# Will this change to a Trainium2 kernel pass its check?

The kernel runs 3 model parts in a row (mamba780, stable3, mt5d) on the 8 cores of one Trainium2 chip. It is written with Tile and Bass and kept as a source tree under src/, which a build step joins into one file. The check builds it, runs it in the instruction-level simulator with the race detector on, and compares the outputs with a reference. The source before the change passes.

## The change

~~~diff
--- a/src/mamba780/intake.py
+++ b/src/mamba780/intake.py
@@ -7,13 +7,14 @@
 def load(kit):
     nc, ins, m = kit.nc, kit.ins, {}
     rows = lambda name: ins["mamba780_" + name][:, :].rearrange("(p k) n -> p k n", k=KD)
-    m["x"] = kit.stream.fetch("m.x", [128, D], ins["mamba780_x"][:, :], BF16)
-    m["w_z"] = kit.stream.fetch("m.w_z", [128, KD, MINE], rows("w_z"), BF16)
+    m["x"] = kit.sbuf("m.x", [128, D], BF16)
+    nc.scalar.dma_start(out=m["x"][:], in_=ins["mamba780_x"][:, :])
     pid = kit.pid = nc.sync.partition_id()
+    m["w_val"] = kit.stream.fetch("m.w_val", [128, KD, MINE], rows("w_u")[:, :, ds(pid * MINE, MINE)], BF16)
     m["taps_rows"] = kit.sbuf("m.taps", [TAPS, 640], BF16)
     taps = ins["mamba780_taps"]
     kit.stream.load(m["taps_rows"], (m["taps_rows"][:, :MINE], taps[:, ds(pid * MINE, MINE)]), (m["taps_rows"][:, MINE:], taps[:, 3072:]))
-    m["w_val"] = kit.stream.fetch("m.w_val", [128, KD, MINE], rows("w_u")[:, :, ds(pid * MINE, MINE)], BF16)
+    m["w_z"] = kit.stream.fetch("m.w_z", [128, KD, MINE], rows("w_z"), BF16)
     m["g_a"] = small(kit, "g_a", KD, 0, BF16)
     nc.scalar.dma_start(out=m["g_a"][:], in_=ins["mamba780_g_a"][:].rearrange("(p k) -> p k", k=KD))
     m["w_dt"] = kit.sbuf("m.w_dt", [128, KD, H], BF16)
--- a/src/mt5d/ffn.py
+++ b/src/mt5d/ffn.py
@@ -17,9 +17,9 @@
     nc.vector.tensor_tensor(out=g1[:], in0=ps[:, 2:, :], in1=roots, op=ALU.mult)
     d["hid"] = kit.sbuf("d.hid", [128, 2, T], BF16)
     nc.vector.scalar_tensor_tensor(out=d["hid"][:], in0=g3[:], scalar=0.5, in1=g1[:], op0=ALU.mult, op1=ALU.mult)
-def send_hidden(kit, d):
+def send_hidden(kit, d, *more):
     d["every"] = kit.sbuf("d.all", [128, 8, 2 * T], BF16)
-    gather(kit, (d["every"][:], d["hid"][:].rearrange("p i t -> p (i t)"), "R p c -> S p R c"))
+    gather(kit, (d["every"][:], d["hid"][:].rearrange("p i t -> p (i t)"), "R p c -> S p R c"), *more)
 def down(kit, d):
     every = d["every"]
     ps = kit.bank(1, "d_down", [T, OUT])
--- a/src/mt5d/memory.py
+++ b/src/mt5d/memory.py
@@ -21,7 +21,7 @@
 def values(kit, d, r):
     if r == 0:
         d["vm"] = kit.sbuf("d.vm", [128, RT, MINE], BF16)
-    ps = kit.bank((3, 6, 7)[r % 3], f"vm_ps{r}", [128, MINE])
+    ps = kit.bank(2 + r % 2, f"vm_ps{r}", [128, MINE])
     over_k(kit, ps[:], [d["memT"][:, k, 128 * r : 128 * r + 128] for k in range(KD)], [d["w_cv"][:, k, :] for k in range(KD)])
     (kit.nc.vector.tensor_copy if r % 2 else kit.nc.scalar.copy)(d["vm"][:, r, :], ps[:])
 
--- a/src/schedule.py
+++ b/src/schedule.py
@@ -9,9 +9,7 @@
 def start(kit, m, s):
     m.update(intake.load(kit))
     intake.load_out(kit, m)
-    loads.pieces(kit, s, "k", 0, 1)
-    loads.projection(kit, s, "q")
-    loads.pieces(kit, s, "k", 1, 2)
+    loads.pieces(kit, s, "k", 0, 2)
 def mamba780(kit, m, s, d, y0):
     qkv.window(kit, s, 0)
     warm_bank(kit, 2, 12)
@@ -22,14 +20,14 @@
     intake.steps_row(kit, m)
     project.steps(kit, m)
     decay.steps(kit, m)
-    project.gates(kit, m)
+    project.channels(kit, m, project.LINKS, 2)
     intake.taps(kit, m)
-    project.channels(kit, m, project.LINKS, 2)
+    project.channels(kit, m, project.VALUES, 3)
     project.tapped(kit, m, project.LINKS, 2)
     decay.decays(kit, m)
+    decay.fades(kit, m)
+    project.gates(kit, m)
     project.gated(kit, m)
-    decay.fades(kit, m)
-    project.channels(kit, m, project.VALUES, 3)
     intake.scalars(kit, m)
     decay.links(kit, m)
     project.tapped(kit, m, project.VALUES, 3)
@@ -49,7 +47,7 @@
     keys.units(kit, s, 8, 16, banks=WIDE)
 def stable3(kit, s, d, y0):
     kit.stream.hold(norm.normed(kit, s, y0))
-    for name in "kv":
+    for name in "qkv":
         loads.projection(kit, s, name)
     loads.pieces(kit, s, "k", 4, 12)
     norm.residual(kit, s, y0)
@@ -61,10 +59,11 @@
     qkv.project(kit, s, "v")
     qkv.fresh(kit, s)
     attention(kit, s, d, y0)
-    warm_bank(kit, 4, 20)
+    warm_bank(kit, 4, 6)
     stable_out.output(kit, s, 0)
     gather(kit, stable_out.send_y(kit, s, 0))
-    stable_out.output(kit, s, 1)
+    memory.keys(kit, d, 0)
+    memory.keys(kit, d, 1)
 def attention(kit, s, d, y0):
     for name in ("S", "G", "P", "pn", "dg"):
         s[name] = {}
@@ -74,8 +73,6 @@
     scores.softmax(kit, s, 0)
     keys.units(kit, s, 20, 32)
     loads.pieces(kit, s, "v", 0, 4)
-    mt5d_loads.memory(kit, d)
-    mt5d_loads.heads(kit, d, "ck", "cv")
     loads.pieces(kit, s, "v", 4, 8)
     scores.scores(kit, s, 1)
     values.spread(kit, s, 0)
@@ -91,19 +88,17 @@
     values.summed(kit, s, 0)
     mt5d_loads.heads(kit, d, "q", "k", "v", "cq")
     mt5d_loads.hidden(kit, d)
+    mt5d_loads.memory(kit, d)
+    mt5d_loads.heads(kit, d, "ck", "cv")
     mt5d_loads.outward(kit, d, "o")
     mt5d_loads.outward(kit, d, "co")
     mt5d_loads.down(kit, d)
     out.store(kit, y0[:, :1536])
     values.spread(kit, s, 2)
-    memory.transposed(kit, d)
-    memory.keys(kit, d, 0)
-    memory.keys(kit, d, 1)
     values.summed(kit, s, 1)
-    for r in range(5):
-        memory.values(kit, d, r)
     values.summed(kit, s, 2)
     stable_out.gather_mix(kit, s)
+    memory.transposed(kit, d)
 def mt5d(kit, s, d):
     y1 = s["every0"][:].rearrange("p r c -> p (r c)")
     stream.turned(kit, d, y1, "g_a")
@@ -116,11 +111,12 @@
     warm_bank(kit, 1, 12)
     selfattn.softmax(kit, d)
     selfattn.mixed(kit, d)
-    stream.send_heads(kit, d, "d.all", stable_out.send_y(kit, s, 1))
-    warm_bank(kit, 2, 20)
+    stream.send_heads(kit, d, "d.all")
+    for r in range(5):
+        memory.values(kit, d, r)
+    warm_bank(kit, 4, 4)
     stream.add_heads(kit, d, d["w_o"])
-    for part in range(2):
-        stable_out.store(kit, s, part)
+    stable_out.store(kit, s, 0)
     warm_bank(kit, 2, 3)
     stream.turned(kit, d, stream.copied(kit, d), "g_c")
     stream.roots(kit, d, stream.halves(d))
@@ -129,7 +125,8 @@
     warm_bank(kit, 3, 2)
     cross.attend(kit, d)
     stream.send_heads(kit, d, "d.all2")
-    warm_bank(kit, 2, 20)
+    stable_out.output(kit, s, 1)
+    warm_bank(kit, 2, 6)
     stream.add_heads(kit, d, d["w_co"])
     warm_bank(kit, 2, 4)
     stream.turned(kit, d, stream.copied(kit, d), "g_m")
@@ -138,9 +135,10 @@
     ffn.project(kit, d)
     stream.roots_row(kit, d)
     ffn.hidden(kit, d)
-    ffn.send_hidden(kit, d)
-    warm_bank(kit, 2, 20)
+    ffn.send_hidden(kit, d, stable_out.send_y(kit, s, 1))
+    warm_bank(kit, 2, 14)
     ffn.down(kit, d)
+    stable_out.store(kit, s, 1)
     ffn.finish(kit, d)
 def run(kit):
     m, s, d = {}, {"raw_k": {}, "raw_v": {}, "kT": {}, "ps": {}, "win": {}}, {"w_down": {}}
~~~

## Review

The change reorders loads, moves projections between PSUM banks and moves the second stable output into mt5d. This read of src/schedule.py is to show the order of stages before the change, and which stage uses which bank around the moved calls.

~~~text
$ cat -n src/schedule.py | sed -n '1,80p'
1	from src.common.consts import late_consts
2	from src.common.exchange import gather
3	from src.common.matmul import warm_bank
4	from src.common.types import BF16, ORDERED
5	from src.mamba780 import decay, intake, mix, out, project
6	from src.mt5d import cross, ffn, loads as mt5d_loads, memory, selfattn, stream
7	from src.stable3 import keys, loads, norm, out as stable_out, qkv, scores, values
8	WIDE = (4, 5, 6, 7)
9	def start(kit, m, s):
10	    m.update(intake.load(kit))
11	    intake.load_out(kit, m)
12	    loads.pieces(kit, s, "k", 0, 1)
13	    loads.projection(kit, s, "q")
14	    loads.pieces(kit, s, "k", 1, 2)
15	def mamba780(kit, m, s, d, y0):
16	    qkv.window(kit, s, 0)
17	    warm_bank(kit, 2, 12)
18	    intake.normed(kit, m)
19	    loads.vectors(kit, s)
20	    mt5d_loads.gains(kit, d)
21	    warm_bank(kit, 6, 4)
22	    intake.steps_row(kit, m)
23	    project.steps(kit, m)
24	    decay.steps(kit, m)
25	    project.gates(kit, m)
26	    intake.taps(kit, m)
27	    project.channels(kit, m, project.LINKS, 2)
28	    project.tapped(kit, m, project.LINKS, 2)
29	    decay.decays(kit, m)
30	    project.gated(kit, m)
31	    decay.fades(kit, m)
32	    project.channels(kit, m, project.VALUES, 3)
33	    intake.scalars(kit, m)
34	    decay.links(kit, m)
35	    project.tapped(kit, m, project.VALUES, 3)
36	    decay.values(kit, m)
37	    mix.mixed(kit, m)
38	    out.gather_mix(kit, m)
39	    late_consts(kit)
40	    qkv.window(kit, s, 1)
41	    qkv.window(kit, s, 2)
42	    keys.units(kit, s, 0, 8, banks=WIDE)
43	    step = out.output(kit, m)
44	    kit.stream.hold(step)
45	    loads.pieces(kit, s, "k", 2, 4)
46	    out.gather_y(kit, m, y0)
47	    norm.scalars(kit, s)
48	    mt5d_loads.gain_columns(kit, d)
49	    keys.units(kit, s, 8, 16, banks=WIDE)
50	def stable3(kit, s, d, y0):
51	    kit.stream.hold(norm.normed(kit, s, y0))
52	    for name in "kv":
53	        loads.projection(kit, s, name)
54	    loads.pieces(kit, s, "k", 4, 12)
55	    norm.residual(kit, s, y0)
56	    qkv.project(kit, s, "q")
57	    qkv.turned(kit, s, "q")
58	    qkv.project(kit, s, "k")
59	    qkv.queries(kit, s)
60	    qkv.turned(kit, s, "k")
61	    qkv.project(kit, s, "v")
62	    qkv.fresh(kit, s)
63	    attention(kit, s, d, y0)
64	    warm_bank(kit, 4, 20)
65	    stable_out.output(kit, s, 0)
66	    gather(kit, stable_out.send_y(kit, s, 0))
67	    stable_out.output(kit, s, 1)
68	def attention(kit, s, d, y0):
69	    for name in ("S", "G", "P", "pn", "dg"):
70	        s[name] = {}
71	    s["mixT"] = kit.sbuf("s.mixT", [80, 4, 96], BF16)
72	    keys.units(kit, s, 16, 20)
73	    scores.scores(kit, s, 0)
74	    scores.softmax(kit, s, 0)
75	    keys.units(kit, s, 20, 32)
76	    loads.pieces(kit, s, "v", 0, 4)
77	    mt5d_loads.memory(kit, d)
78	    mt5d_loads.heads(kit, d, "ck", "cv")
79	    loads.pieces(kit, s, "v", 4, 8)
80	    scores.scores(kit, s, 1)
~~~

Lines 9 to 80 gave the order before the change: load q stands in start, stable output 1 ends stable3. This read is to show the remaining order of stages in src/schedule.py: where do the moved calls stand?

~~~text
$ cat -n src/schedule.py | sed -n '80,152p'
80	    scores.scores(kit, s, 1)
81	    values.spread(kit, s, 0)
82	    scores.softmax(kit, s, 1)
83	    keys.units(kit, s, 32, 40)
84	    values.spread(kit, s, 1)
85	    keys.units(kit, s, 40, 48)
86	    loads.pieces(kit, s, "v", 8, 12)
87	    for part in range(2):
88	        loads.out_weights(kit, s, part)
89	    scores.scores(kit, s, 2)
90	    scores.softmax(kit, s, 2)
91	    values.summed(kit, s, 0)
92	    mt5d_loads.heads(kit, d, "q", "k", "v", "cq")
93	    mt5d_loads.hidden(kit, d)
94	    mt5d_loads.outward(kit, d, "o")
95	    mt5d_loads.outward(kit, d, "co")
96	    mt5d_loads.down(kit, d)
97	    out.store(kit, y0[:, :1536])
98	    values.spread(kit, s, 2)
99	    memory.transposed(kit, d)
100	    memory.keys(kit, d, 0)
101	    memory.keys(kit, d, 1)
102	    values.summed(kit, s, 1)
103	    for r in range(5):
104	        memory.values(kit, d, r)
105	    values.summed(kit, s, 2)
106	    stable_out.gather_mix(kit, s)
107	def mt5d(kit, s, d):
108	    y1 = s["every0"][:].rearrange("p r c -> p (r c)")
109	    stream.turned(kit, d, y1, "g_a")
110	    stream.roots(kit, d, [y1[:, :384], y1[:, 384:]])
111	    warm_bank(kit, 4, 3)
112	    selfattn.project(kit, d)
113	    stream.roots_row(kit, d)
114	    stream.begin(kit, d, y1)
115	    selfattn.scores(kit, d)
116	    warm_bank(kit, 1, 12)
117	    selfattn.softmax(kit, d)
118	    selfattn.mixed(kit, d)
119	    stream.send_heads(kit, d, "d.all", stable_out.send_y(kit, s, 1))
120	    warm_bank(kit, 2, 20)
121	    stream.add_heads(kit, d, d["w_o"])
122	    for part in range(2):
123	        stable_out.store(kit, s, part)
124	    warm_bank(kit, 2, 3)
125	    stream.turned(kit, d, stream.copied(kit, d), "g_c")
126	    stream.roots(kit, d, stream.halves(d))
127	    warm_bank(kit, 3, 3)
128	    cross.queries(kit, d)
129	    warm_bank(kit, 3, 2)
130	    cross.attend(kit, d)
131	    stream.send_heads(kit, d, "d.all2")
132	    warm_bank(kit, 2, 20)
133	    stream.add_heads(kit, d, d["w_co"])
134	    warm_bank(kit, 2, 4)
135	    stream.turned(kit, d, stream.copied(kit, d), "g_m")
136	    stream.roots(kit, d, stream.halves(d))
137	    warm_bank(kit, 3, 3)
138	    ffn.project(kit, d)
139	    stream.roots_row(kit, d)
140	    ffn.hidden(kit, d)
141	    ffn.send_hidden(kit, d)
142	    warm_bank(kit, 2, 20)
143	    ffn.down(kit, d)
144	    ffn.finish(kit, d)
145	def run(kit):
146	    m, s, d = {}, {"raw_k": {}, "raw_v": {}, "kT": {}, "ps": {}, "win": {}}, {"w_down": {}}
147	    with kit.tc.manual_schedule(engines=ORDERED):
148	        start(kit, m, s)
149	        y0 = kit.sbuf("s.y0", [128, 2560], BF16)
150	        mamba780(kit, m, s, d, y0[:, :1536])
151	        stable3(kit, s, d, y0)
152	        mt5d(kit, s, d)
~~~

The schedule moves output 1, send_y 1 and store 1. This grep of src/stable3/out.py is to show which tiles and banks they read and write: what lives longer now?

~~~text
$ grep -rnE . src/stable3/out.py
1:from src.common.exchange import gather
2:from src.common.matmul import over_k
3:from src.common.types import ALU, BF16
4:from src.stable3.config import NEXT, REST, B, E, H
5:def gather_mix(kit, s):
6:    s["all"] = kit.sbuf("s.all", [E, 8, H, B], BF16)
7:    gather(kit, (s["all"][:].rearrange("e r h b -> e r (h b)"), s["mixT"][:].rearrange("e h b -> e (h b)"), "R p c -> S p R c"))
8:def output(kit, s, part):
9:    name, width, at = (("w_next", NEXT, 0), ("w_rest", REST, NEXT))[part]
10:    every, w = s["all"], s[name]
11:    ps = kit.bank(2 + part, f"y1_ps{part}", [B, width])
12:    last = over_k(kit, ps[:], [every[:, k // H, k % H, :] for k in range(32)], [w[:, k, :] for k in range(32)])
13:    y = s[f"y{part}"] = kit.sbuf(f"s.y{part}_", [B, width], BF16)
14:    kit.nc.vector.tensor_tensor(out=y[:], in0=ps[:], in1=s["res"][:, at : at + width], op=ALU.add)
15:    return last
16:def send_y(kit, s, part):
17:    s[f"every{part}"] = kit.sbuf(f"s.every{part}", [B, 8, (NEXT, REST)[part]], BF16)
18:    return s[f"every{part}"][:], s[f"y{part}"][:], "R p c -> S p R c"
19:def store(kit, s, part):
20:    lo, width = ((0, NEXT), (8 * NEXT, REST))[part]
21:    kit.nc.sync.dma_start(out=kit.outs[1][:, lo : lo + 8 * width], in_=s[f"every{part}"][:].rearrange("p r c -> p (r c)"))
~~~

This grep of the exchange file is to show how gather joins several payloads: what does a second payload share with the first?

~~~text
$ grep -rnE . src/common/exchange.py
1:ALL = [list(range(8))]
2:def gather(kit, *sends):
3:    with kit.tc.collective(replica_groups=ALL, shared_outs=[every for every, _, _ in sends], sems=len(sends)) as link:
4:        due = [link.remote_dma_broadcast_einops(every, mine, remote_sem=came, repeat=how) for came, (every, mine, how) in zip(link.sems, sends)]
5:        for came, inc, (every, _, _) in zip(link.sems, due, sends):
6:            link.wait_inc(came, inc, acquire=[every])
~~~

The read of the schedule placed send_heads at lines 119 and 131. This read is to show stream.py of mt5d: which banks and tiles do turned, send_heads and add_heads use between the moved calls?

~~~text
$ grep -rnE . src/mt5d/stream.py
1:from src.common.exchange import gather
2:from src.common.matmul import over_k, transposes, warm
3:from src.common.types import ACT, ALU, BF16, F32
4:from src.mt5d.config import EPS, KD, PAIRS, D, T
5:HALF = D // 2
6:def small(kit, name, width, at, dtype=F32):
7:    return kit.sbuf("d.small", [128, width], dtype, part=at)
8:def begin(kit, d, x):
9:    d["x"] = kit.bank(6, "d_stream", [T, 2, 512])[:, :, :HALF]
10:    for i in range(2):
11:        kit.nc.tensor.matmul(d["x"][:, i, :], lhsT=kit.consts.ident[:T, :T], rhs=x[:, HALF * i : HALF * i + HALF], start=True, stop=True)
12:def halves(d, cols=None):
13:    return [d["x"][:, i, :] for i in range(2)]
14:def turned(kit, d, x, gain):
15:    nc = kit.nc
16:    d["hT"] = kit.sbuf("d.hT", [128, KD, T], BF16)
17:    flat = kit.bank(0, "d_x_t", [128, KD, 128], BF16)
18:    cols = x.rearrange("t (p k) -> t k p", k=KD)
19:    d["hT_done"] = transposes(kit, flat[:, :, :], [cols[:, k, :] for k in range(KD)], kit.consts.ident)
20:    for k0, k1 in ((0, 3), (3, KD)):
21:        scale = d[gain][:, k0:k1].unsqueeze(2).to_broadcast([128, k1 - k0, T])
22:        nc.vector.tensor_tensor(out=d["hT"][:, k0:k1, :], in0=flat[:, k0:k1, :T], in1=scale, op=ALU.mult)
23:def roots(kit, d, parts):
24:    nc = kit.nc
25:    ms, rs = small(kit, "ms", 2, 96)[:T, :], small(kit, "rs", 1, 128)[:T, :]
26:    junk = kit.sbuf("d.junk", [T, HALF], BF16)
27:    for i, part in enumerate(parts):
28:        nc.scalar.activation(out=junk[:], in_=part, func=ACT.Square, scale=D**-0.5, accum_out=ms[:, i : i + 1])
29:    nc.gpsimd.tensor_scalar(out=rs, in0=ms[:, 0:1], scalar1=ms[:, 1:2], scalar2=EPS, op0=ALU.add, op1=ALU.add)
30:    nc.gpsimd.tensor_tensor(out=rs, in0=rs, in1=kit.consts.minus_half[:T, :], op=ALU.pow)
31:    d["rs"] = rs
32:def roots_row(kit, d):
33:    ps = kit.bank(5, "d_roots", [128, T])
34:    d["R"] = kit.sbuf("d.R", [128, T], F32)
35:    kit.nc.tensor.matmul(ps[:], lhsT=d["rs"].to_broadcast([T, 128]), rhs=kit.consts.ident32[:T, :T], start=True, stop=True)
36:    kit.nc.scalar.copy(d["R"][:], ps[:])
37:def copied(kit, d):
38:    x = kit.sbuf("d.xn", [T, D], BF16)
39:    for i, part in enumerate(halves(d)):
40:        kit.nc.vector.tensor_copy(x[:, HALF * i : HALF * i + HALF], part)
(71 lines in all)
~~~

The grep of mt5d stream.py stopped at line 40. This read is to show lines 41 to 71: how do send_heads and add_heads create d.all and d.all2, and on which banks?

~~~text
$ cat -n src/mt5d/stream.py | sed -n '41,71p'
41	    return x[:]
42	def head_rows(h):
43	    return slice(64 * (h % 2), 64 * (h % 2) + 64), h // 2
44	def across(kit, bank, w, right, width):
45	    ps = kit.bank(bank, f"across{bank}", [128, 2, width])
46	    for slot, (lo, n) in enumerate(((0, 128), (128, 64))):
47	        over_k(kit, ps[:n, slot, :], [w[:, k, lo : lo + n] for k in range(KD)], right)
48	    return ps
49	def split(kit, out, ps, scale=None):
50	    nc, width = kit.nc, ps.shape[2]
51	    if scale is None:
52	        nc.vector.tensor_copy(out[:, 0::2, :], ps[:64, :, :])
53	        nc.scalar.copy(out[:, 1, :], ps[64:, 0, :])
54	    else:
55	        nc.vector.tensor_tensor(out=out[:, 0::2, :], in0=ps[:64, :, :], in1=scale[:64, :].unsqueeze(1).to_broadcast([64, 2, width]), op=ALU.mult)
56	        nc.vector.tensor_tensor(out=out[:, 1, :], in0=ps[64:, 0, :], in1=scale[64:, :], op=ALU.mult)
57	def take(kit, d, out):
58	    d["mixT"] = kit.sbuf("d.mixT", [128, 2, T], BF16)
59	    kit.nc.gpsimd.memset(d["mixT"][64:, 1, :], 0.0)
60	    kit.nc.vector.tensor_copy(d["mixT"][:, 0, :], out[:, 0, :])
61	    kit.nc.scalar.copy(d["mixT"][:64, 1, :], out[:64, 1, :])
62	def send_heads(kit, d, place, *more):
63	    d["every"] = kit.sbuf(place, [128, 8, 2 * T], BF16)
64	    gather(kit, (d["every"][:], d["mixT"][:].rearrange("p s t -> p (s t)"), "R p c -> S p R c"), *more)
65	def add_heads(kit, d, w):
66	    every = d["every"]
67	    left = [every[:, 2 * i, :T] for i in range(PAIRS)] + [every[:64, 2 * i, T:] for i in range(PAIRS)]
68	    for half, out in enumerate(halves(d)):
69	        cols = slice(HALF * half, HALF * half + HALF)
70	        step = over_k(kit, out, left, [w[:, 0, i, cols] for i in range(PAIRS)] + [w[:64, 1, i, cols] for i in range(PAIRS)], first=False)
71	    return step
~~~

Output part 1 reads s.all, after the sends of both d.all and d.all2 in the new order. The code depends on what Tile promises for two tiles at one offset. This grep is to show which docs pages speak of overlapping, offset and release: where is the rule for a tile read after a later tile takes its bytes?

~~~text
$ grep -rnE '(overlap|releas|deadlock|offset=)' docs
(library or docs, not printed)
~~~

docs/trainium-docs/programming-models/02-tile.md line 48 begins the placement rule. This read is to show what happens to the older tile when it is still read after a newer overlapping tile is written: refusal, wait or stale read?

~~~text
$ cat -n docs/trainium-docs/programming-models/02-tile.md | sed -n '26,86p'
(library or docs, not printed)
~~~

This grep is to show where s.all, s.res and other late-lived names are made or used in src: does anything rebuild s["all"] before output 1?

~~~text
$ grep -rnE '("s\.all"|s\["all"\]|"d\.all|"s\.res"|s\["res"\]|every1|every\{part\}|stable_out|m\.all|"d\.small"|gain_rows|diag)' src
src/stable3/norm.py:21:    s["res"] = kit.sbuf("s.res", [B, MINE], BF16)
src/stable3/norm.py:22:    nc.gpsimd.dma_start(out=s["res"][:, :NEXT], in_=y0[ROWS:, ds(pid * NEXT, NEXT)])
src/stable3/norm.py:23:    nc.gpsimd.dma_start(out=s["res"][:, NEXT:], in_=y0[ROWS:, ds(pid * REST + 8 * NEXT, REST)])
src/stable3/plan.py:20:    "s.all": (ACTS, 6144),
src/stable3/plan.py:22:    "s.every1": (V2, 3584),
src/stable3/plan.py:31:    "s.diag0": (CONST + 3808, 256),
src/stable3/plan.py:32:    "s.diag1": (ACTS + 17472, 256),
src/stable3/plan.py:33:    "s.diag2": (ACTS + 23840, 256),
src/stable3/plan.py:36:    "s.res": (_A + 11776, 640),
src/stable3/scores.py:36:    dg = s["dg"][i] = kit.sbuf(f"s.diag{i}", [128, 4, 2, 4, H], BF16)
src/stable3/out.py:6:    s["all"] = kit.sbuf("s.all", [E, 8, H, B], BF16)
src/stable3/out.py:7:    gather(kit, (s["all"][:].rearrange("e r h b -> e r (h b)"), s["mixT"][:].rearrange("e h b -> e (h b)"), "R p c -> S p R c"))
src/stable3/out.py:10:    every, w = s["all"], s[name]
src/stable3/out.py:14:    kit.nc.vector.tensor_tensor(out=y[:], in0=ps[:], in1=s["res"][:, at : at + width], op=ALU.add)
src/stable3/out.py:17:    s[f"every{part}"] = kit.sbuf(f"s.every{part}", [B, 8, (NEXT, REST)[part]], BF16)
src/stable3/out.py:18:    return s[f"every{part}"][:], s[f"y{part}"][:], "R p c -> S p R c"
src/stable3/out.py:21:    kit.nc.sync.dma_start(out=kit.outs[1][:, lo : lo + 8 * width], in_=s[f"every{part}"][:].rearrange("p r c -> p (r c)"))
src/mamba780/intake.py:49:    m["taps"] = kit.sbuf("m.diags", [128, 5, TAPS, 128], BF16)
src/mamba780/plan.py:7:    "m.diags": (KT0 + 24576, 5120),
src/mamba780/plan.py:31:    "m.all": (ACTS, 6176),
src/mamba780/out.py:21:    m["all"] = kit.sbuf("m.all", [128, 8, 386], BF16)
src/schedule.py:7:from src.stable3 import keys, loads, norm, out as stable_out, qkv, scores, values
src/schedule.py:65:    stable_out.output(kit, s, 0)
src/schedule.py:66:    gather(kit, stable_out.send_y(kit, s, 0))
src/schedule.py:67:    stable_out.output(kit, s, 1)
src/schedule.py:106:    stable_out.gather_mix(kit, s)
src/schedule.py:119:    stream.send_heads(kit, d, "d.all", stable_out.send_y(kit, s, 1))
src/schedule.py:123:        stable_out.store(kit, s, part)
src/schedule.py:131:    stream.send_heads(kit, d, "d.all2")
src/mt5d/stream.py:7:    return kit.sbuf("d.small", [128, width], dtype, part=at)
src/mt5d/plan.py:34:    "d.all": (ACTS, 3072),
src/mt5d/plan.py:35:    "d.all2": (ACTS + 3072, 3072),
src/mt5d/plan.py:36:    "d.small": (_A, 512),
src/mt5d/plan.py:37:    "d.gain_rows": (ACTS + 19936, 1536),
src/mt5d/ffn.py:21:    d["every"] = kit.sbuf("d.all", [128, 8, 2 * T], BF16)
src/mt5d/loads.py:6:    d["gain_rows"] = kit.sbuf("d.gain_rows", [3, D], BF16)
src/mt5d/loads.py:8:        kit.nc.gpsimd.dma_start(out=d["gain_rows"][i : i + 1, :], in_=kit.ins["mt5d_" + name][:].rearrange("(one n) -> one n", one=1))
src/mt5d/loads.py:11:    cols = d["gain_rows"][:].rearrange("g (p k) -> g k p", k=KD)
src/mt5d/loads.py:13:    columns = kit.sbuf("d.small", [128, 3, KD], BF16)
~~~

The docs state that tiles placed with offset= may overlap, and that the first write to such a tile waits until each tile written before it on the same bytes has been used for the last time; s["all"] is made only in src/stable3/out.py line 6. Beside the overlay of s.all, the order of instructions may be held by other code. This grep is to show how engines are ordered.

~~~text
$ grep -rnE '(ORDERED|def after|section|tile_critical|add_dep|manual_schedule)' src
src/schedule.py:4:from src.common.types import BF16, ORDERED
src/schedule.py:147:    with kit.tc.manual_schedule(engines=ORDERED):
src/common/stream.py:14:        with self.kit.tc.tile_critical(name=f"load{self.started}", done={(sem, 16 * len(pieces)): [tile[:]]}) as section:
src/common/stream.py:16:                after(self.kit, section, self.held_by.ins, "the stream pauses for an exchange")
src/common/order.py:3:def after(kit, later, earlier, reason):
src/common/types.py:9:ORDERED = {_ENGINE.PE, _ENGINE.Activation, _ENGINE.DVE, _ENGINE.SP, _ENGINE.Pool}
~~~

The lines of out.py and stream.py showed y1_ps1 on bank 3 and d_stream on banks 6 and 7. This grep is to show src/common/matmul.py whole: on which engine do over_k and warm_bank stand?

~~~text
$ grep -rnE . src/common/matmul.py
1:def over_k(kit, out, left, right, first=True, last=True):
2:    begun = None
3:    for k, (a, b) in enumerate(zip(left, right, strict=True)):
4:        step = kit.nc.tensor.matmul(out, lhsT=a, rhs=b, start=first and k == 0, stop=last and k == len(left) - 1, skip_group_check=not first)
5:        begun = begun or step
6:    return begun
7:def transposes(kit, out, blocks, ident):
8:    for i, block in enumerate(blocks):
9:        rows = block.shape[0]
10:        step = kit.nc.tensor.transpose(out[: block.shape[1], i, :rows], block, ident[:rows, :rows])
11:    return step
12:def warm(kit, out, times=1):
13:    m, a, b = out.shape
14:    for _ in range(times):
15:        rhs = kit.consts.ident[:, :b].unsqueeze(1).to_broadcast([128, a, b])
16:        kit.nc.tensor.matmul(out, lhsT=kit.consts.ident[:, :m], rhs=rhs, start=True, stop=True)
17:def warm_bank(kit, bank, times):
18:    warm(kit, kit.bank(bank, "heat", [128, 4, 128])[:], times)
~~~

The matmul helper showed over_k and warm issue on tensor. The schedule names ORDERED engines PE, Activation, DVE, SP and Pool in src/common/types.py line 9. This read of the page 02-tile.md, lines 182 to 225, is to show what it says of an instruction that waits for a tile whose bytes an instruction placed later on the engine still uses: is it refused as a deadlock?

~~~text
$ cat -n docs/trainium-docs/programming-models/02-tile.md | sed -n '182,225p'
(library or docs, not printed)
~~~

The manual-schedule rule at lines 184 and 206 of 02-tile.md bears on the question: a listed engine keeps, within the region, to the order in which the kernel was written (line 184), and the build ends with "Deadlock detected!" when the slot that an instruction waits for is freed by nothing but a later instruction of the same engine (line 206).

## Verdict

1. The change moves stable_out.output(kit, s, 1) from the end of stable3 to after send_heads "d.all2". It also moves loads, memory.keys and memory.values, and mamba780 projections.
2. Output 1 reads s["all"] by over_k on tensor (stable3/out.py lines 10 to 12). s.all lies at ACTS, 6144 bytes; d.all at ACTS, 3072 bytes; d.all2 at ACTS+3072, 3072 bytes. Both overlap s.all.
3. Before, output 1 stood ahead of both gathers, so s.all had its last use before d.all was written.
4. Now Tile makes the first write of d.all wait for that last use. schedule.py line 147 keeps PE in written order, and add_heads for w_o, whose matmuls read d.all, stands on PE ahead of output 1. The gather waits for output 1, output 1 stands behind add_heads, and add_heads waits for the gather. The send of d.all2 also stands ahead of output 1 in the schedule.
5. Banks: memory.values on 2 and 3 avoids d_stream on 6 and 7; output 1 takes bank 3.
6. Still open: w_q now follows the stream hold, the later mt5d loads on sync, and the order of the early loads. They weigh less than the cycle of step 4.

Forecast: deadlock.

## The check

~~~text
tile_stack_mamba780_stable3_mt5d.py: 37 modules, 1248 lines
E   concourse.bass_interp.DeadlockException: Deadlock detected!
E   Tile d_all_2815 (needed by I-2816, InstRemoteDMABroadcastHostgenTriggerAnt from src/common/exchange.py:3) is waiting for a slot of tag 'offset=188608 bytes=3072 bufs=1 align_bytes=32' of pool 'arena' (bufs=1); live tiles on the bytes of that tag's free slots: s_all_2574.
E   If tiles on the same bytes must be live at the same time, give one of them other bytes, for example with offset= or a larger ring window.
Core 0 deadlocked waiting for tile slot d_all_2815 (space=SB, bytes=393216, tag=Some("offset=188608 bytes=3072 bufs=1 align_bytes=32_arena_95")) in I-2816
(cores stuck: [0]; every core's waits and its program are in check.log)
1 failed
~~~

## Finding the cause

The check stopped in the scheduler: d_all waits for the slot that s_all_2574 holds. The s.w_next bytes at KT0 are 6144 long, the size of d.all and d.all2 together. Which lines in src use w_next, kT0 or KT0, so that a later user would show?

~~~text
$ grep -rnE 'w_next|w_pg|KT0|\["kT"\]|s\.kT|f"w_|"every"\]|add_heads' src
src/stable3/plan.py:1:from src.common.plan import ACTS, CONST, KT0, KT1, KT2, V0, V1, V2, WIN
src/stable3/plan.py:5:    "s.kT0": (KT0, 32768),
src/stable3/plan.py:6:    "s.kT1": (KT1, 32768),
src/stable3/plan.py:7:    "s.kT2": (KT2, 32768),
src/stable3/plan.py:18:    "s.w_next": (KT0, 6144),
src/stable3/plan.py:19:    "s.w_rest": (KT0 + 6144, 14336),
src/stable3/scores.py:12:            keys = s["kT"][i][:, b // 4, :, lane : lane + CHUNKS]
src/stable3/out.py:9:    name, width, at = (("w_next", NEXT, 0), ("w_rest", REST, NEXT))[part]
src/stable3/keys.py:9:        s["kT"][block] = kit.sbuf(f"s.kT{block}", [E, GROUPS, STEPS, 128], BF16)
src/stable3/keys.py:14:    out = s["kT"][block][:, group % GROUPS, 8 * half : 8 * half + 8, :]
src/mamba780/intake.py:25:    m["w_pg"] = kit.sbuf("m.w_pg", [128, KD, 256], BF16)
src/mamba780/intake.py:26:    nc.scalar.dma_start(out=m["w_pg"][:], in_=rows("w_u")[:, :, 3072:])
src/mamba780/project.py:13:        w, lo = (m["w_pg"], 128 * at) if i >= PUT else (m["w_val"], 128 * i)
src/mamba780/plan.py:1:from src.common.plan import ACTS, KT0, KT1, V2
src/mamba780/plan.py:4:    "m.w_pg": (KT0, 6144),
src/mamba780/plan.py:5:    "m.w_val": (KT0 + 6144, 9216),
src/mamba780/plan.py:6:    "m.w_z": (KT0 + 15360, 9216),
src/mamba780/plan.py:7:    "m.diags": (KT0 + 24576, 5120),
src/mamba780/plan.py:8:    "m.tanh": (KT0 + 29696, 1536),
src/mamba780/plan.py:9:    "m.tanh2": (KT0 + 31232, 1536),
src/schedule.py:118:    stream.add_heads(kit, d, d["w_o"])
src/schedule.py:130:    stream.add_heads(kit, d, d["w_co"])
src/common/plan.py:1:CONST, KT0, KT1, KT2 = 0, 4096, 36864, 69632
src/mt5d/selfattn.py:9:    d["qT"], d["kT"] = kit.sbuf("d.qT", [E, H, T], BF16), kit.sbuf("d.kT", [E, H, T], BF16)
src/mt5d/selfattn.py:17:    split(kit, d["kT"], d["k_ps"], d["R"])
src/mt5d/selfattn.py:22:        nc.tensor.matmul(s_ps[:, h, :], lhsT=d["qT"][:, h, :], rhs=d["kT"][:, h, :], start=True, stop=True)
src/mt5d/stream.py:63:    d["every"] = kit.sbuf(place, [128, 8, 2 * T], BF16)
src/mt5d/stream.py:64:    gather(kit, (d["every"][:], d["mixT"][:].rearrange("p s t -> p (s t)"), "R p c -> S p R c"), *more)
src/mt5d/stream.py:65:def add_heads(kit, d, w):
src/mt5d/stream.py:66:    every = d["every"]
src/mt5d/plan.py:1:from src.common.plan import ACTS, CONST, KT0, KT1, KT2, V0, WIN
src/mt5d/plan.py:4:    "d.mem": (KT0 + 20480, 7680),
src/mt5d/plan.py:6:    "d.w_ck": (KT0 + 28160, 2304),
src/mt5d/plan.py:7:    "d.w_cv": (KT0 + 30464, 2304),
src/mt5d/ffn.py:21:    d["every"] = kit.sbuf("d.all", [128, 8, 2 * T], BF16)
src/mt5d/ffn.py:22:    gather(kit, (d["every"][:], d["hid"][:].rearrange("p i t -> p (i t)"), "R p c -> S p R c"), *more)
src/mt5d/ffn.py:24:    every = d["every"]
~~~

The users of the KT0 bytes are asked beside this. This grep of check.log is to show the waits the scheduler lists at the stop: which instructions hold s_all, and is any other tile waiting for a slot?

~~~text
$ grep -rnE '(s_all_2574|d_all_2815|waiting for a? ?slot|waiting for tile slot)' check.log
1880:Core 0 deadlocked waiting for tile slot d_all_2815 (space=SB, bytes=393216, tag=Some("offset=188608 bytes=3072 bufs=1 align_bytes=32_arena_95")) in instruction I-2816
2129:E   Tile d_all_2815 (needed by I-2816, InstRemoteDMABroadcastHostgenTriggerAnt from src/common/exchange.py:3) is waiting for a slot of tag 'offset=188608 bytes=3072 bufs=1 align_bytes=32' of pool 'arena' (bufs=1); live tiles on the bytes of that tag's free slots: s_all_2574.
~~~

The log shows d_all_2815 held back by s_all_2574, and the plans printed name only s.w_next at KT0 to KT0+6144 after mamba780 and s.kT0. Which banks do the mt5d files take, so that output 1 on bank 3 and memory.values on 2 and 3 can be placed?

~~~text
$ grep -rnE '(bank|across)\(' src/mt5d
src/mt5d/selfattn.py:8:    q_ps = across(kit, 1, d["w_q"], right, T)
src/mt5d/selfattn.py:11:    k_ps = across(kit, 2, d["w_k"], right, T)
src/mt5d/selfattn.py:13:    v_ps = d["v_ps"] = kit.bank(3, "d_v", [T, MINE])
src/mt5d/selfattn.py:20:    s_ps = d["s_ps"] = kit.bank(4, "d_s", [T, H, T])
src/mt5d/selfattn.py:39:    flat = kit.bank(5, "d_p_t", [T, H, T], BF16)
src/mt5d/selfattn.py:43:    out = kit.bank(1, "d_mix", [128, 2, T])
src/mt5d/cross.py:8:    split(kit, d["qT"], across(kit, 1, d["w_cq"], [d["hT"][:, k, :] for k in range(KD)], T))
src/mt5d/cross.py:10:    s = d["cs"][h] = kit.bank(2 + 2 * (h % 2), f"d_cs{h}", [T, SRC])
src/mt5d/cross.py:26:    flat = kit.bank(0, f"d_cp_t{h}", [128, RT, 128], BF16)
src/mt5d/cross.py:42:    d["cmix"] = kit.bank(1, "d_cmix", [128, 2, T])
src/mt5d/stream.py:9:    d["x"] = kit.bank(6, "d_stream", [T, 2, 512])[:, :, :HALF]
src/mt5d/stream.py:17:    flat = kit.bank(0, "d_x_t", [128, KD, 128], BF16)
src/mt5d/stream.py:33:    ps = kit.bank(5, "d_roots", [128, T])
src/mt5d/stream.py:44:def across(kit, bank, w, right, width):
src/mt5d/stream.py:45:    ps = kit.bank(bank, f"across{bank}", [128, 2, width])
src/mt5d/memory.py:8:        flat = kit.bank((3, 6, 7)[k % 3], f"mem_t{k}", [128, RT, 128], BF16)
src/mt5d/memory.py:16:        ps = kit.bank((3, 6, 7)[(2 * half + slot) % 3], f"km_ps{half}{slot}", [n, 320])
src/mt5d/memory.py:24:    ps = kit.bank(2 + r % 2, f"vm_ps{r}", [128, MINE])
src/mt5d/ffn.py:8:    ps = d["gu"] = kit.bank(1, "d_gu", [128, 4, T])
src/mt5d/ffn.py:25:    ps = kit.bank(1, "d_down", [T, OUT])
src/mt5d/loads.py:10:    flat = kit.bank(4, "gains_t", [128, KD, 4], BF16)
~~~

The bank question is asked beside this one. This read of cross.py is to show the readers of its banks and the tiles it uses: are all its PSUM reads written ahead of output 1, and does it place a tile on KT0?

~~~text
$ cat -n src/mt5d/cross.py | sed -n '1,48p'
1	from src.common.matmul import over_k, transposes
2	from src.common.types import ACT, ALU, AXIS, BF16
3	from src.mt5d.config import H, KD, RT, SCALE, SRC, E, T
4	from src.mt5d.stream import across, head_rows, small, split, take
5	WIDE = 512
6	def queries(kit, d):
7	    d["qT"] = kit.sbuf("d.qT", [E, H, T], BF16)
8	    split(kit, d["qT"], across(kit, 1, d["w_cq"], [d["hT"][:, k, :] for k in range(KD)], T))
9	def scores(kit, d, h):
10	    s = d["cs"][h] = kit.bank(2 + 2 * (h % 2), f"d_cs{h}", [T, SRC])
11	    for lo, hi in ((0, WIDE), (WIDE, SRC)):
12	        kit.nc.tensor.matmul(s[:, lo:hi], lhsT=d["qT"][:, h, :], rhs=d["kmT"][:, h, lo:hi], start=True, stop=True)
13	def tops(kit, d, h):
14	    nc = kit.nc
15	    var = d["var"][h] = small(kit, f"cross{h}", 4, 224 + 32 * h)[:T, :]
16	    nc.vector.tensor_reduce(out=var[:, 0:1], in_=d["cs"][h][:], axis=AXIS.X, op=ALU.max)
17	    nc.vector.scalar_tensor_tensor(out=var[:, 0:1], in0=var[:, 0:1], scalar=-1.0, in1=d["rs8"], op0=ALU.mult, op1=ALU.mult)
18	def exponents(kit, d, h):
19	    p = d["cp"][h] = kit.sbuf("d.p", [T, SRC], BF16, part=2 * SRC * h)
20	    var = d["var"][h]
21	    kit.nc.scalar.activation(out=p[:], in_=d["cs"][h][:], func=ACT.Exp, scale=d["rs8"], bias=var[:, 0:1], accum_out=var[:, 1:2])
22	def weights(kit, d, h):
23	    nc, p, total = kit.nc, d["cp"][h], d["var"][h][:, 1:2]
24	    nc.vector.reciprocal(total, total)
25	    nc.vector.tensor_scalar(out=p[:], in0=p[:], scalar1=total, scalar2=None, op0=ALU.mult)
26	    flat = kit.bank(0, f"d_cp_t{h}", [128, RT, 128], BF16)
27	    transposes(kit, flat[:, :, :], [p[:, 128 * r : 128 * r + 128] for r in range(RT)], kit.consts.ident)
28	    pT = kit.sbuf("d.pT", [128, RT, T], BF16, part=2 * RT * T * h)
29	    nc.vector.tensor_copy(pT[:], flat[:, :, :T])
30	    rows, slot = head_rows(h)
31	    over_k(kit, d["cmix"][rows, slot, :], [d["vm"][:, r, E * h : E * h + E] for r in range(RT)], [pT[:, r, :] for r in range(RT)])
32	def attend(kit, d):
33	    d["cs"], d["cp"], d["var"] = {}, {}, {}
34	    d["rs8"] = small(kit, "rs8", 1, 320)[:T, :]
35	    kit.nc.vector.tensor_single_scalar(out=d["rs8"], in_=d["rs"], scalar=SCALE, op=ALU.mult)
36	    for h in range(2):
37	        scores(kit, d, h)
38	    for h in range(2):
39	        tops(kit, d, h)
40	        exponents(kit, d, h)
41	    scores(kit, d, 2)
42	    d["cmix"] = kit.bank(1, "d_cmix", [128, 2, T])
43	    weights(kit, d, 0)
44	    tops(kit, d, 2)
45	    exponents(kit, d, 2)
46	    weights(kit, d, 1)
47	    weights(kit, d, 2)
48	    take(kit, d, d["cmix"])
~~~

The grep of bank lines and cross.py shows the cross-attention scores on banks 2 to 5 written and read before send_heads "d.all2", and no tile of cross.py on KT0. Does the kernel pass when d.all and d.all2 leave the bytes of s.all for those of s.w_next?

The message says that d_all_2815, needed by the broadcast I-2816 of exchange.py, waits for a slot at offset 188608 while s_all_2574 is live there. In the plans s.all is (ACTS, 6144), d.all is (ACTS, 3072) and d.all2 is (ACTS + 3072, 3072). The change moved stable_out.output(kit, s, 1), whose matmuls read s["all"], behind send_heads "d.all" and send_heads "d.all2". The first broadcast needs the last use of s.all, and that use stands on PE behind the add_heads matmuls that read d.all, which the broadcast fills. PE keeps the written order under manual_schedule, so neither can start. The move of output 1 in src/schedule.py set it off, since src/mt5d/plan.py kept the offsets of both d tiles.

~~~diff
--- a/src/mt5d/plan.py
+++ b/src/mt5d/plan.py
@@ -31,8 +31,8 @@
     **{f"d.g{i}": (WIN + 17472 + 768 * i, 768) for i in range(4)},
     "d.junk": (WIN + 20544, 768),
     "d.R": (WIN + 21312, 384),
-    "d.all": (ACTS, 3072),
-    "d.all2": (ACTS + 3072, 3072),
+    "d.all": (KT0, 3072),
+    "d.all2": (KT0 + 3072, 3072),
     "d.small": (_A, 512),
     "d.gain_rows": (ACTS + 19936, 1536),
 }
~~~

The build likely orders everything and the check passes. At KT0 the last earlier tile is s.w_next, 6144 bytes, read by output 0 before either send; s.w_rest begins at KT0 + 6144 and d.mem at KT0 + 20480.

~~~text
tile_stack_mamba780_stable3_mt5d.py: 37 modules, 1248 lines
Relative error of output 0 in the simulator: 3.911e-03
Relative error of output 1 in the simulator: 4.921e-03
Relative error of output 2 in the simulator: 7.563e-03
1 passed
~~~

## Why

The change moved stable_out.output(kit, s, 1), whose matmuls read s.all, behind both send_heads calls in src/schedule.py. In the plans s.all was (ACTS, 6144), d.all (ACTS, 3072) and d.all2 (ACTS + 3072, 3072). The broadcast into d.all needed the last use of s.all; that use stood on PE behind the add_heads matmuls for w_o, which read what the broadcast brings. Tile's scheduler stopped the build, naming d_all_2815 as waiting and s_all_2574 as live. The patch moved d.all and d.all2 to KT0 and KT0 + 3072, and the check passed; the runs do not isolate d.all2's share. What held, before the change and in the version that passed, was that no send_heads call written between gather_mix and output 1 had its target on the bytes of s.all; in the version that failed, two had.

Read before the verdict: src/schedule.py:1-80, src/schedule.py:80-152, src/mt5d/stream.py:41-71, docs/trainium-docs/programming-models/02-tile.md:26-86, docs/trainium-docs/programming-models/02-tile.md:182-225.
